# Will this change to a Trainium2 kernel pass its check?

The kernel runs 3 model parts in a row (vith, stable3, phimoe) on the 8 cores of one Trainium2 chip. It is written with Tile and Bass and kept as a source tree under src/, which a build step joins into one file. The check builds it, runs it in the instruction-level simulator with the race detector on, and compares the outputs with a reference. The source before the change passes.

## The change

~~~diff
--- a/src/common/sections.py
+++ b/src/common/sections.py
@@ -1,7 +1,7 @@
 TILES = {
     "vith": (
         "eye low lowT one_row sel sel2 cols colf eps st mv rcp upper one_all zero b_qkv row_qkv bcol_a hT xn xn2 w_raw w_qkv xs qk v "
-        "qkT P w_o w_up w_down own b_o b_down xo got mix mT h2 h2T x1 all2 h2r hid0 hid1 part0 part1 part2 inbox y0 n1 nT row3 "
+        "qkT P w_o w_up w_down own b_o b_down got mix mT h2 h2T x1 all2 h2r hid0 hid1 part0 part1 part2 inbox y0 n1 nT row3 "
         "bcol rows4 angles raw3 w3 tmp3 alln hn w_o3 gates gates_f chosen chosen_b count route pick pick_g place_b slot places gates_all "
         "chosen_all w_gate0 w_gate1 w_gate1b w_upm cs sn qk3 v3 mix3 "
     ).split(),
--- a/src/common/sems.py
+++ b/src/common/sems.py
@@ -10,7 +10,7 @@
     "rp",
     "hn",
     "gate",
-    "xo",
+    "mth", "mtd", "bank", "bst", "x1c", "xo",
     "r_mix", "r_h20", "r_h20b", "r_h21", "r_h22",
     "r_in0", "r_in1", "r_in2", "r_in3", "r_in2b", "r_in3b", "r_m", "r_m2",
     "r_n1", "r_n2", "r_h", "r_res",
--- a/src/vith/finish.py
+++ b/src/vith/finish.py
@@ -8,7 +8,7 @@
     u = GROUPS[g]
     rows = slice(32 * u, 32 * u + 32)
     k.pe.wait_ge(s.cst_d, 2)
-    k.dve.wait_ge(s.xo, 2)
+    k.dve.wait_ge(s.xo, 1)
     add, out = (lambda c, x=x: x[rows, 320 * c : 320 * c + 320] for x in (T.x1, T.y0))
     sel = T.sel if g else T.sel2
     return fold(k, d, T.inbox[:, 1 - g % 2], 0, 320, (s.r_in0, s.r_in1)[g % 2], 2 * GAIN * (g // 2 + 1), add, out, sel)
--- a/src/vith/norm2.py
+++ b/src/vith/norm2.py
@@ -4,22 +4,35 @@
 from src.common.stream import N
 from src.common.types import OP
 from src.vith.config import GROUPS
+from src.vith.out_proj import bank
 ROWS = slice(0, 96)
 BY_ACT = 6
-def part(k, n, cols, after_d):
-    k.dve.wait_ge(k.s.d_free, after_d)
-    return norm.part(k, n, k.t.x1[:], ROWS, 1280, range(cols.start // 320, cols.stop // 320))
-def rows(k, n, last):
+def rows(k, n, d):
+    s, T, act, dve = k.s, k.t, k.act, k.dve
+    for b in range(4):
+        dve.wait_ge(*((s.d_full, d + b // 2 + 1) if b % 2 else (s.bank, b // 2 + 1)))
+        last = dve.bn_stats(T.st[ROWS, n % 3, b, :], bank(k, d, b))
+        if b < 3:
+            last.then_inc(s.bst, 1)
+        act.wait_ge(*((s.bst, b + 1) if b < 3 else (s.n_st, n + 1)))
+        act.copy(T.x1[:, 320 * b : 320 * b + 320], bank(k, d, b)).then_inc(s.x1c, 1)
     norm.root(k, n, ROWS, last)
-    norm.center(k, n, k.t.x1[:], ROWS, k.t.h2[:])
-def add_bias(k, n):
+    mv = T.mv[ROWS, n % 3]
+    dve.wait_ge(s.n_rs, n + 1)
+    dve.wait_ge(s.x1c, 4)
+    slots = [k.pd[(d + u) % 2][ROWS] for u in range(2)]
+    for lo, m, src, done in ((0, 2, slots[0][:, :, :320], s.d_free), (640, 1, slots[1][:, :1, :320], s.n_xn), (960, 1, slots[1][:, 1:, :320], s.d_free)):
+        out = T.h2[:, lo : lo + 320 * m].rearrange("p (b n) -> p b n", b=m)
+        dve.tensor_scalar(out, src, mv[:, 0:1], mv[:, 2:3], OP.subtract, OP.mult).then_inc(done, 1)
+def add_bias(k, after_d):
     s, T, pool = k.s, k.t, k.pool
     pool.wait_ge(s.ld[N["b_down"] % 16], 16 * (N["b_down"] // 16 + 1))
-    pool.wait_ge(s.n_xn, n + 1)
+    pool.wait_ge(s.x1c, 4)
+    pool.wait_ge(s.d_free, after_d)
     pool.tensor_tensor(T.x1[:], T.x1[:], T.b_down[:], OP.add).then_inc(s.xo, 1)
-def columns(k, n, a, d):
+def columns(k, a, d, after_d):
     s, T, pe = k.s, k.t, k.pe
-    pe.wait_ge(s.n_xn, n + 1)
+    pe.wait_ge(s.d_free, after_d)
     halves = blocks(k.pa[a % 2], 4, 96), blocks(k.pd[d % 2], 6, 96)
     pe.wait_ge(s.a_free, max(a - 1, 0))
     flip(k, halves[0], T.h2[:], ROWS, range(4), 10).then_inc(s.a_full, 1)
@@ -31,9 +44,9 @@
     k.dve.wait_ge(s.d_full, d + 1)
     k.dve.tensor_copy(out[:, 4:], halves[1]).then_inc(s.d_free, 1)
     return a + 1, d + 1
-def send_first(k, n):
+def send_first(k, after_d):
     s, lo = k.s, 32 * GROUPS[0]
-    k.pool.wait_ge(s.n_xn, n + 1)
+    k.pool.wait_ge(s.d_free, after_d)
     for i, (recv, sent) in enumerate(((s.r_h20, s.t_h20), (s.r_h20b, s.t_h2))):
         push(k, k.t.h2r[:, i], k.t.h2[lo + i : lo + 32 : 2, :], recv, sent, repeat="R p n -> S (R p) n")
 def send(k, after_a, after_d):
--- a/src/vith/order.py
+++ b/src/vith/order.py
@@ -79,7 +79,6 @@
     a = project(a)
     a = columns(4, a)
     a = columns(5, a)
-    out_proj.add_bias(k, flipped[5])
     return a, d
 def attention(k, a, d):
     cols, held = a, None
@@ -126,24 +125,23 @@
     out_proj.send_mix(k, 1, d)
     for j in range(2):
         weights.combine(k, j)
-    a = weights.bias(k, a)
-    a, d = out_proj.flip_mix(k, a, d)
-    warm.keep_d(k, d, k.t.qkT[:, 0, :512], 2)
-    after = a, d
-    for cols in (slice(0, 640), slice(640, 960), slice(960, 1280)):
-        d = out_proj.project(k, cols, d, *after)
-        last = norm2.part(k, 6, cols, d)
+    warm.keep_d(k, d, k.t.qkT[:, 0, :512], 3)
+    out_proj.seed(k, d)
+    a = out_proj.flip_mix(k, a)
+    normed = out_proj.project(k, d, a)
+    norm2.rows(k, 6, d)
+    d = normed
     phimoe_load.first(k, d)
-    norm2.rows(k, 6, last)
-    norm2.send_first(k, 6)
+    norm2.send_first(k, normed)
     d = prep.hidden_bias(k, d)
-    a, d = norm2.columns(k, 6, a, d)
+    a, d = norm2.columns(k, a, d, normed)
     norm2.send(k, a, d)
-    norm2.add_bias(k, 6)
+    norm2.add_bias(k, normed)
     prep.scale_up(k)
     warm.table(k, FN.Gelu_apprx_tanh)
+    a = weights.bias(k, a)
     some = k.t.raw3[:, 0, 0].rearrange("p j c -> p (j c)")[:, :512]
-    warm.keep_d(k, d, some, 8)
+    warm.keep_d(k, d, some, 3)
     a, d = norm2.first_columns(k, 0, a, d)
     k.pe.wait_ge(k.s.a_free, a - 1)
     for _ in range(3):
--- a/src/vith/out_proj.py
+++ b/src/vith/out_proj.py
@@ -1,49 +1,43 @@
 from src.common.exchange import GAIN, push
 from src.common.flip import blocks, flip
 from src.common.stream import N
-from src.common.types import OP
 ROWS = slice(0, 96)
-def add_bias(k, after_a):
-    s, T, pool = k.s, k.t, k.pool
+def bank(k, d, b):
+    return k.pd[(d + b // 2) % 2][ROWS, b % 2, :320]
+def seed(k, d):
+    s, T, pe = k.s, k.t, k.pe
     for n in ("b_o", *(f"own{i}" for i in range(6))):
-        pool.wait_ge(s.ld[N[n] % 16], 16 * (N[n] // 16 + 1))
-    pool.wait_ge(s.n_xn, 6)
-    pool.wait_ge(s.a_full, after_a)
-    pool.wait_ge(s.wsv, 1)
-    pool.tensor_tensor(T.xo[:], T.own[:], T.b_o[:], OP.add).then_inc(s.xo, 1)
+        pe.wait_ge(s.ld[N[n] % 16], 16 * (N[n] // 16 + 1))
+    pe.wait_ge(s.d_free, d)
+    for b in range(4):
+        for x in (T.own, T.b_o):
+            pe.matmul(bank(k, d, b), T.eye[ROWS, ROWS], x[:, 320 * b : 320 * b + 320], start=x is T.own, stop=False)
 def send_mix(k, u, after_d):
     k.pool.wait_ge(k.s.hello, GAIN)
     k.pool.wait_ge(k.s.d_free, after_d)
     push(k, k.t.got[48 * u : 48 * u + 48], k.t.mix[:, 3 * u : 3 * u + 3], k.s.r_mix, k.s.t_mix, rearrange="R (S p) t c -> S (t p) R c")
-def flip_mix(k, a, d):
+def flip_mix(k, a):
     s, T, pe = k.s, k.t, k.pe
-    src = T.got[:].rearrange("p r c -> p (r c)")
+    src, slot = T.got[:].rearrange("p r c -> p (r c)"), k.pa[a % 2]
     pe.wait_ge(s.r_mix, 2 * GAIN)
-    halves = blocks(k.pa[a % 2], 5, 96), blocks(k.pd[d % 2], 5, 96)
+    halves = [blocks(slot[:, u : u + 1], 5, 96) for u in range(2)]
     pe.wait_ge(s.a_free, max(a - 1, 0))
-    flip(k, halves[0], src, ROWS, range(5), 10).then_inc(s.a_full, 1)
-    pe.wait_ge(s.d_free, max(d - 1, 0))
-    flip(k, halves[1], src, ROWS, range(5, 10), 10).then_inc(s.d_full, 1)
-    k.act.wait_ge(s.a_full, a + 1)
+    flip(k, halves[0], src, ROWS, range(5), 10).then_inc(s.mth, 1)
+    flip(k, halves[1], src, ROWS, range(5, 10), 10).then_inc(s.a_full, 1)
+    k.act.wait_ge(s.mth, 1)
     k.act.copy(T.mT[:, :5], halves[0]).then_inc(s.a_free, 1)
-    k.dve.wait_ge(s.d_full, d + 1)
-    k.dve.tensor_copy(T.mT[:, 5:], halves[1]).then_inc(s.d_free, 1)
-    return a + 1, d + 1
-def project(k, cols, d, after_a, after_d):
+    k.dve.wait_ge(s.a_full, a + 1)
+    k.dve.tensor_copy(T.mT[:, 5:], halves[1]).then_inc(s.mtd, 1)
+    return a + 1
+def project(k, d, after_a):
     s, T, pe = k.s, k.t, k.pe
-    ps, n = k.pd[d % 2], (cols.stop - cols.start) // 320
     pe.wait_ge(s.a_free, after_a)
-    pe.wait_ge(s.d_free, max(d - 1, after_d))
+    pe.wait_ge(s.mtd, 1)
     for w in ("w_o0", "w_o1"):
         pe.wait_ge(s.ld[N[w] % 16], 16 * (N[w] // 16 + 1))
-    for u in range(n):
-        lo = cols.start + u * 320
+    for b in range(4):
         for j in range(10):
-            op = pe.matmul(ps[ROWS, u, :320], T.mT[:, j, :], T.w_o[:, j, lo : lo + 320], start=j == 0, stop=j == 9)
-    op.then_inc(s.d_full, 1)
-    k.dve.wait_ge(s.xo, 1)
-    k.dve.wait_ge(s.d_full, d + 1)
-    x1, xo = (x[:, cols].rearrange("p (u n) -> p u n", u=n) for x in (T.x1, T.xo))
-    k.dve.tensor_tensor(x1, ps[ROWS, :n, :320], xo, OP.add).then_inc(s.d_free, 1)
-    return d + 1
+            op = pe.matmul(bank(k, d, b), T.mT[:, j, :], T.w_o[:, j, 320 * b : 320 * b + 320], start=False, stop=j == 9)
+        op.then_inc(s.d_full if b % 2 else s.bank, 1)
+    return d + 2
 
--- a/src/vith/plan.py
+++ b/src/vith/plan.py
@@ -19,7 +19,6 @@
     "own": (165376, (96, 1280), BF, 0, 2),
     "b_o": (205696, (96, 1280), BF, 0, 2),
     "b_down": (208256, (96, 1280), BF, 0, 3),
-    "xo": (190336, (96, 1280), F32, 1, 2),
     "got": (167936, (96, 8, 160), BF, 1, 2),
     "mix": (170496, (128, 6, 160), BF, 1, 2),
     "mT": (172416, (128, 10, 96), BF, 2, 2),
~~~

## Review

The diff moves the residual and bias sum from Pool into PE matmuls in PSUM, drops tile xo, and rewrites norm2.rows around bank, bst and x1c. Opening the order of calls first: what stands before and after the hunk at line 126 of src/vith/order.py?

~~~text
$ cat -n src/vith/order.py | sed -n '84,163p'
84	def attention(k, a, d):
85	    cols, held = a, None
86	    def ring(k, a):
87	        return k.pa[a % 2], max(a - 1, cols)
88	    def value_rows(t, a):
89	        return qkv.project(k, "v", t, a, bias, ring)
90	    for i in range(2):
91	        d = attend.row_max(k, 0, i, d, cols)
92	    a = bias = prep.bias_row(k, "v", a, ring)
93	    a = value_rows(0, a)
94	    d = scored = attend.row_max(k, 0, 2, d, cols)
95	    a = value_rows(1, a)
96	    for n in range(4):
97	        if n < 3:
98	            d = attend.row_max(k, n + 1, 0, d, cols)
99	        if n < 2:
100	            a = held = value_rows((2, 5)[n], a)
101	        d = lifted = attend.lift_part(k, n, d, scored)
102	        if n < 3:
103	            d = attend.row_max(k, n + 1, 1, d, cols)
104	        else:
105	            warm.keep_d(k, d, k.t.qkT[:, 0, :512], 2)
106	        a = attend.weights(k, n, 0, a, lifted)
107	        if n == 3:
108	            a = attend.weights(k, n, 1, a, lifted)
109	        if n:
110	            d = attend.values(k, n - 1, d, held)
111	            if n == 2:
112	                out_proj.send_mix(k, 0, d)
113	        else:
114	            a = value_rows(3, a)
115	        if n < 3:
116	            d = scored = attend.row_max(k, n + 1, 2, d, cols)
117	        for j in range(1 + (n == 3), 3):
118	            a = attend.weights(k, n, j, a, lifted)
119	            if n == 0 and j == 1:
120	                a = value_rows(4, a)
121	        held = a
122	    warm.keep_d(k, d, k.t.qkT[:, 0, :512], 5)
123	    d = attend.values(k, 3, d, held)
124	    return a, d
125	def owner(k, a, d):
126	    out_proj.send_mix(k, 1, d)
127	    for j in range(2):
128	        weights.combine(k, j)
129	    a = weights.bias(k, a)
130	    a, d = out_proj.flip_mix(k, a, d)
131	    warm.keep_d(k, d, k.t.qkT[:, 0, :512], 2)
132	    after = a, d
133	    for cols in (slice(0, 640), slice(640, 960), slice(960, 1280)):
134	        d = out_proj.project(k, cols, d, *after)
135	        last = norm2.part(k, 6, cols, d)
136	    phimoe_load.first(k, d)
137	    norm2.rows(k, 6, last)
138	    norm2.send_first(k, 6)
139	    d = prep.hidden_bias(k, d)
140	    a, d = norm2.columns(k, 6, a, d)
141	    norm2.send(k, a, d)
142	    norm2.add_bias(k, 6)
143	    prep.scale_up(k)
144	    warm.table(k, FN.Gelu_apprx_tanh)
145	    some = k.t.raw3[:, 0, 0].rearrange("p j c -> p (j c)")[:, :512]
146	    warm.keep_d(k, d, some, 8)
147	    a, d = norm2.first_columns(k, 0, a, d)
148	    k.pe.wait_ge(k.s.a_free, a - 1)
149	    for _ in range(3):
150	        k.pe.matmul(k.pa[a % 2][:, 0, :], k.t.eye[:], some, start=True, stop=True)
151	    return a, d
152	def fold(k, g, d):
153	    d = finish.fold_group(k, g, d)
154	    finish.give_credit(k, g, d)
155	    return d
156	def mlp_groups(k, a, d, y0):
157	    blocks, held = (a, d), []
158	    for i in range(2):
159	        for f in range(HID):
160	            a = mlp.up(k, 0, GROUPS[0], f, a, i, blocks)
161	            if i == 0 and f == 2:
162	                a, d = second = norm2.first_columns(k, 1, a, d)
163	            if i and f in (1, 3):
~~~

The lines show the old order: weights.bias, flip_mix, three projections, norm2.rows, then hidden_bias and columns. Hazards named: norm2.rows calls norm.root with last but drops norm.center, so counts n_st, n_rs, n_xn, d_free and the PSUM slots need tracing. Who increments and waits on these semaphores, on xo, wsv, and on st and mv in src/?

~~~text
$ grep -rnE '\.(n_st|n_rs|n_xn|xo|wsv|st|mv|bst|bank)\b' src
src/common/norm.py:5:        op = k.dve.bn_stats(k.t.st[rows, n % 3, i, :], x[:, i * w : (i + 1) * w])
src/common/norm.py:9:        op = k.dve.bn_stats(k.t.st[rows, n % 3, i, :], x[:, cols])
src/common/norm.py:13:    st, mv = k.t.st[rows, n % 3, :pieces], k.t.mv[rows, n % 3]
src/common/norm.py:14:    last.then_inc(s.n_st, 1)
src/common/norm.py:15:    dve.wait_ge(s.n_st, n + 1)
src/common/norm.py:18:    mv = k.t.mv[:, n % 3]
src/common/norm.py:21:    k.pool.tensor_tensor(mv[:, 2:3], mv[:, 3:4], k.t.eps[:, 1:2], OP.pow).then_inc(s.n_rs, 1)
src/common/norm.py:23:    mv = k.t.mv[rows, n % 3]
src/common/norm.py:24:    k.dve.wait_ge(k.s.n_rs, n + 1)
src/common/norm.py:25:    k.dve.tensor_scalar(out, x, mv[:, 0:1], mv[:, 2:3], OP.subtract, OP.mult).then_inc(k.s.n_xn, 1)
src/common/warm.py:12:    k.act.activation(k.t.mv[:, 0, 7:8], k.t.eps[:, 0:1], fn)
src/vith/norm2.py:18:    pool.wait_ge(s.n_xn, n + 1)
src/vith/norm2.py:19:    pool.tensor_tensor(T.x1[:], T.x1[:], T.b_down[:], OP.add).then_inc(s.xo, 1)
src/vith/norm2.py:22:    pe.wait_ge(s.n_xn, n + 1)
src/vith/norm2.py:36:    k.pool.wait_ge(s.n_xn, n + 1)
src/vith/order.py:69:    prep.scale_weights(k, k.dve, "v", range(10), k.s.wsv)
src/vith/finish.py:11:    k.dve.wait_ge(s.xo, 2)
src/vith/finish.py:38:    k.pe.wait_ge(s.n_xn, n + 1)
src/vith/out_proj.py:10:    pool.wait_ge(s.n_xn, 6)
src/vith/out_proj.py:12:    pool.wait_ge(s.wsv, 1)
src/vith/out_proj.py:13:    pool.tensor_tensor(T.xo[:], T.own[:], T.b_o[:], OP.add).then_inc(s.xo, 1)
src/vith/out_proj.py:44:    k.dve.wait_ge(s.xo, 1)
src/vith/out_proj.py:46:    x1, xo = (x[:, cols].rearrange("p (u n) -> p u n", u=n) for x in (T.x1, T.xo))
src/vith/embed.py:22:    pe.wait_ge(s.n_xn, t + 1)
src/vith/qkv.py:11:        pe.wait_ge(s.wsc if part == "qk" else s.wsv, 2 if part == "qk" else 1)
src/phimoe/norm.py:16:    k.pool.wait_ge(k.s.n_xn, n + 1)
~~~

The grep showed n_st incremented at src/common/norm.py line 14, n_rs at 21, n_xn at 25; waits on n_xn also in finish.py 38 and phimoe/norm.py 16. In the new rows, the last bn_stats is passed to norm.root, and act waits n_st before that function attaches an increment. Where does root attach it, and what separates bn_aggr from later readers?

~~~text
$ cat -n src/common/norm.py | sed -n '1,40p'
1	from src.common.types import EPS, OP
2	def part(k, n, x, rows, width, quarters):
3	    w = width // 4
4	    for i in quarters:
5	        op = k.dve.bn_stats(k.t.st[rows, n % 3, i, :], x[:, i * w : (i + 1) * w])
6	    return op
7	def whole(k, n, x, rows):
8	    for i, cols in enumerate((slice(0, 512), slice(512, 1024), slice(1024, 1280))):
9	        op = k.dve.bn_stats(k.t.st[rows, n % 3, i, :], x[:, cols])
10	    return op
11	def root(k, n, rows, last, pieces=4):
12	    s, dve = k.s, k.dve
13	    st, mv = k.t.st[rows, n % 3, :pieces], k.t.mv[rows, n % 3]
14	    last.then_inc(s.n_st, 1)
15	    dve.wait_ge(s.n_st, n + 1)
16	    dve.bn_aggr(mv[:, 0:2], st[:]).then_inc(s.n_ag, 1)
17	    k.pool.wait_ge(s.n_ag, n + 1)
18	    mv = k.t.mv[:, n % 3]
19	    k.pool.tensor_tensor(mv[:, 3:4], mv[:, 1:2], k.t.eps[:, 0:1], OP.add).then_inc(s.n_sd, 1)
20	    k.pool.wait_ge(s.n_sd, n + 1)
21	    k.pool.tensor_tensor(mv[:, 2:3], mv[:, 3:4], k.t.eps[:, 1:2], OP.pow).then_inc(s.n_rs, 1)
22	def center(k, n, x, rows, out):
23	    mv = k.t.mv[rows, n % 3]
24	    k.dve.wait_ge(k.s.n_rs, n + 1)
25	    k.dve.tensor_scalar(out, x, mv[:, 0:1], mv[:, 2:3], OP.subtract, OP.mult).then_inc(k.s.n_xn, 1)
~~~

The lines show root attaches n_st to the last bn_stats, and DVE waits for it, so n_st reaches 7 with the fourth bank's statistics. New hazard: d_free now also means that h2 is complete, so another increment could meet the wait for normed. Which lines of src/ increment or wait on d_free?

~~~text
$ grep -rnE 'd_free|def hidden_bias|def (keep_d|first|bias|combine)\b' src
src/stable3/order.py:74:def first(k, a, d, y0):
src/stable3/order.py:96:        k.dve.wait_ge(k.s.d_free, d)
src/stable3/finish.py:6:    eng, copy, free, full, ring = ((k.dve, k.dve.tensor_copy, s.d_free, s.d_full, k.pd), (k.act, k.act.copy, s.a_free, s.a_full, k.pa))[h]
src/stable3/finish.py:36:    k.pool.wait_ge(k.s.d_free, after_d)
src/stable3/weights.py:4:def combine(k, j):
src/stable3/weights.py:22:def bias(k, a):
src/stable3/out_proj.py:7:    pe.wait_ge(s.d_free, after_d)
src/stable3/out_proj.py:17:    eng, free, full, ps = ((k.act, s.a_free, s.a_full, k.pa), (k.dve, s.d_free, s.d_full, k.pd))[ring]
src/stable3/out_proj.py:45:    k.pool.wait_ge(s.d_free, after_d)
src/stable3/attend.py:24:    k.pe.wait_ge(k.s.d_free, after_d)
src/stable3/attend.py:36:    pe.wait_ge(s.d_free, max(d - 1, 0))
src/stable3/qkv.py:28:    free, full, ring = (s.d_free, s.d_full, k.pd) if by else (s.a_free, s.a_full, k.pa)
src/common/warm.py:6:def keep_d(k, d, data, count):
src/common/warm.py:7:    k.pe.wait_ge(k.s.d_free, max(d - 1, 0))
src/common/sections.py:27:    return {use: tiles(k, name) for use in ((k.s.a_full, a), (k.s.a_free, a), (k.s.d_full, d), (k.s.d_free, d))}
src/common/fold.py:14:    pe.wait_ge(s.d_free, max(d - 1, 0))
src/common/fold.py:19:    op.then_inc(s.d_free, 1)
src/common/sems.py:3:    "d_full", "d_free",
src/common/softmax.py:8:    k.pe.wait_ge(s.d_free, max(d - 1, 0))
src/common/softmax.py:11:    k.dve.tensor_reduce(out, scores, axis, OP.max, negate=True).then_inc(s.d_free, 1)
src/common/softmax.py:15:    k.pe.wait_ge(s.d_free, after)
src/common/softmax.py:20:    k.dve.tensor_copy(out, moved).then_inc(s.d_free, 1)
src/common/softmax.py:37:    dve.tensor_tensor(out, sums[:, :, :80], r.unsqueeze(2).to_broadcast([128, count, 80]), OP.mult).then_inc(s.d_free, 1)
src/vith/norm2.py:10:    k.dve.wait_ge(k.s.d_free, after_d)
src/vith/norm2.py:26:    pe.wait_ge(s.d_free, max(d - 1, 0))
src/vith/norm2.py:32:    k.dve.tensor_copy(out[:, 4:], halves[1]).then_inc(s.d_free, 1)
src/vith/norm2.py:43:    k.pool.wait_ge(s.d_free, after_d)
src/vith/norm2.py:54:        (BY_ACT, 1, 10 - BY_ACT, k.dve.tensor_copy, k.dve, s.d_free, s.d_full, d, k.pd[d % 2]),
src/vith/mlp.py:22:            pe.wait_ge((s.a_free, s.d_free)[j > 0], held[j > 0])
src/vith/mlp.py:37:        eng, free, full, n, ring = ((k.act, s.a_free, s.a_full, a, k.pa), (k.dve, s.d_free, s.d_full, d, k.pd))[c]
src/vith/mlp.py:59:    k.pool.wait_ge(s.d_free, after_d)
src/vith/finish.py:16:    k.pool.wait_ge(k.s.d_free, after_d)
src/vith/finish.py:20:    k.pool.wait_ge(k.s.d_free, after_d)
src/vith/finish.py:28:    k.dve.wait_ge(k.s.d_free, after_d)
src/vith/finish.py:39:    k.pe.wait_ge(s.d_free, max(d - 1, 0))
src/vith/finish.py:42:    k.dve.tensor_copy(T.nT[:, g], out).then_inc(s.d_free, 1)
src/vith/finish.py:43:    k.pool.wait_ge(s.d_free, d + 1)
src/vith/out_proj.py:16:    k.pool.wait_ge(k.s.d_free, after_d)
src/vith/out_proj.py:25:    pe.wait_ge(s.d_free, max(d - 1, 0))
src/vith/out_proj.py:30:    k.dve.tensor_copy(T.mT[:, 5:], halves[1]).then_inc(s.d_free, 1)
(69 lines in all)
~~~

That list was cut at 40 of 69 lines, so it did not show the hidden_bias code; src/vith/out_proj.py and norm2.py increments of d_free there are on DVE. Following hidden_bias from src/vith/order.py line 139: which engine increments d_free in src/vith/prep.py?

~~~text
$ grep -rnE 'd_free|d_full|a_free|a_full|def |bcol_a|\.sel\b|b_o\b|own' src/vith/prep.py
7:def to_float(k, lo, hi, last, count):
11:def scale_weights(k, eng, part, js, sem):
22:def bias_columns(k):
25:    k.dve.tensor_copy(k.t.bcol_a[:, :, 0], k.t.cols[:, lo : lo + 10])
26:def bias_row(k, part, a, ring=deep):
33:    pe.wait_ge(s.a_free, free)
36:        pe.matmul(slot[rows, 0, :n], t.bcol_a[:, j, :], t.w_raw[:, PARTS[part], j], start=j < 4, stop=j > 5 and j != 8)
38:    pe.matmul(slot[:32, 0, :n], t.eye[:1, :32], b, start=False, stop=True).then_inc(s.a_full, 1)
39:    act.wait_ge(s.a_full, a + 1)
40:    act.copy(t.row_qkv[:, PARTS[part]].rearrange("p s n -> p (s n)"), slot[:, 0, :n]).then_inc(s.a_free, 1)
42:def hidden_bias(k, d):
47:    pe.wait_ge(s.d_free, max(d - 1, 0))
52:    op.then_inc(s.d_full, 1)
53:    dve.wait_ge(s.d_full, d + 1)
55:    dve.tensor_tensor(b_up, sums, b_up, OP.add).then_inc(s.d_free, 1)
57:def scale_up(k):
~~~

Lines 47 to 55 of src/vith/prep.py show hidden_bias increments d_free on DVE, the same queue as the three tensor_scalar of the new rows, so that hazard rests on DVE order. Memory next: own and b_o are now read by PE in seed after send_mix. Which tiles of src/vith/plan.py lie at their bytes, and in which phases?

~~~text
$ cat -n src/vith/plan.py | sed -n '1,80p'
1	from src.common.types import BF, F32
2	TENSORS = {
3	    "b_qkv": (2848, (1, 3, 160), BF, 0, 0),
4	    "row_qkv": (3808, (128, 3, 160), BF, 0, 0),
5	    "bcol_a": (4768, (128, 10, 32), BF, 0, 0),
6	    "hT": (16384, (128, 10, 768), BF, 0, 0),
7	    "xn": (31744, (128, 2, 1280), BF, 0, 0),
8	    "xn2": (71840, (128, 1280), BF, 0, 0),
9	    "w_raw": (44544, (128, 3, 10, 160), BF, 0, 0),
10	    "w_qkv": (54144, (128, 3, 10, 160), BF, 0, 0),
11	    "xs": (190336, (128, 6, 1280), BF, 0, 0),
12	    "qk": (36864, (128, 6, 4, 128), BF, 0, 1),
13	    "v": (63744, (128, 6, 2, 81), BF, 0, 1),
14	    "qkT": (65696, (128, 4, 768), BF, 0, 1),
15	    "P": (16384, (128, 2, 6, 768), BF, 1, 1),
16	    "w_o": (75776, (128, 10, 1280), BF, 0, 2),
17	    "w_up": (139776, (128, 10, 640), BF, 0, 4),
18	    "w_down": (152576, (128, 5, 1280), BF, 0, 4),
19	    "own": (165376, (96, 1280), BF, 0, 2),
20	    "b_o": (205696, (96, 1280), BF, 0, 2),
21	    "b_down": (208256, (96, 1280), BF, 0, 3),
22	    "xo": (190336, (96, 1280), F32, 1, 2),
23	    "got": (167936, (96, 8, 160), BF, 1, 2),
24	    "mix": (170496, (128, 6, 160), BF, 1, 2),
25	    "mT": (172416, (128, 10, 96), BF, 2, 2),
26	    "h2": (174336, (96, 1280), BF, 2, 2),
27	    "h2T": (176896, (128, 3, 10, 2, 16), BF, 2, 4),
28	    "x1": (178816, (96, 1280), F32, 2, 6),
29	    "all2": (16384, (128, 3, 8, 10, 2, 16), BF, 2, 4),
30	    "h2r": (183936, (128, 2, 1280), BF, 2, 3),
31	    "hid0": (50944, (128, 5, 256), BF, 3, 4),
32	    "hid1": (53504, (128, 5, 256), BF, 3, 4),
33	    "part0": (56064, (128, 1280), BF, 3, 4),
34	    "part1": (58624, (128, 1280), BF, 3, 6),
35	    "part2": (61184, (128, 1280), BF, 3, 6),
36	    "inbox": (64256, (128, 2, 2, 1280), BF, 3, 6),
37	    "y0": (183936, (96, 1280), BF, 4, 8),
38	    "n1": (186496, (96, 1280), BF, 4, 5),
39	    "nT": (189056, (128, 2, 10, 32), BF, 3, 6),
40	}
41	FIRST = ["x0a", "x0b", "x1", "w_q", "w_k", "b_q", "b_k", "x2", "x3", "x4", "x5", "w_v", "b_v", "g_a", "b_a"]
42	SECOND = [f"own{t}" for t in range(6)] + ["g_m", "b_m", "b_up", "b_o", "b_down"]
43	W_O = ["w_o0", "w_o1"]
44	THIRD = ["w_up", "w_down"]
~~~

src/vith/plan.py shows own at 165376 (2560 bytes, to got at 167936), b_o from 205696 to b_down at 208256, both marked to phase 2, and xo in phases 1 to 2. Next, from the diff hunk in src/common/sections.py: how are tiles and semaphores bound there?

~~~text
$ cat -n src/common/sections.py | sed -n '1,75p'
1	TILES = {
2	    "vith": (
3	        "eye low lowT one_row sel sel2 cols colf eps st mv rcp upper one_all zero b_qkv row_qkv bcol_a hT xn xn2 w_raw w_qkv xs qk v "
4	        "qkT P w_o w_up w_down own b_o b_down xo got mix mT h2 h2T x1 all2 h2r hid0 hid1 part0 part1 part2 inbox y0 n1 nT row3 "
5	        "bcol rows4 angles raw3 w3 tmp3 alln hn w_o3 gates gates_f chosen chosen_b count route pick pick_g place_b slot places gates_all "
6	        "chosen_all w_gate0 w_gate1 w_gate1b w_upm cs sn qk3 v3 mix3 "
7	    ).split(),
8	    "first": (
9	        "eye low lowT sel eps st mv rcp x1 inbox y0 n1 nT row3 rows4 w3 alln hn w_o3 w_upm cs sn P3a0 P3a1 P3b0 P3b1 part3 "
10	        "qkT3 qk3 v3 mix3 inbox3 mT3 rot turn w_dn_a0 w_dn_b "
11	    ).split(),
12	    "second": (
13	        "eye low lowT sel eps st mv rcp y0 row3 rows4 w3 hn w_o3 cs sn P3a0 P3a1 P3b0 P3b1 part3 y1 qkT3 qk3 v3 mix3 inbox3 "
14	        "mT3 rot turn h hall res slot places backs "
15	    ).split(),
16	    "third": (
17	        "eye sel colf y0 slot pick w_gate0 w_gate1 w_gate1b w_upm inbox3 w_dn_b w_dn_a0 w_dn_a1 hall y1b hid_rows sg hid4 hxT yx backs "
18	        "res inbox4 y2 "
19	    ).split(),
20	}
21	def tiles(k, name):
22	    return [getattr(k.t, n)[:] for n in TILES[name]] + [p[:] for p in k.pa + k.pd]
23	def marked(k, name, mark):
24	    k.pe.sem_inc(mark, 1)
25	    return {(mark, 1): tiles(k, name)}
26	def finished(k, name, a, d):
27	    return {use: tiles(k, name) for use in ((k.s.a_full, a), (k.s.a_free, a), (k.s.d_full, d), (k.s.d_free, d))}
~~~

src/common/sections.py shows lists of tiles, an increment of a mark on PE and end counts; it did not show a rule on the order of wait and increment. Still open: who overwrites own, b_o, and the bytes xo held. phimoe_load is called from src/vith/order.py line 136 after the projections. Which lines name it, and which tiles are placed at 165376, 190336 or 205696 onward?

~~~text
$ grep -rnE 'phimoe_load|\((16[5-9]|19[0-9]|20[0-9]|18[89])[0-9]{3}, \(|def first\(|def sweep|"(bcol|raw3|w3|row3|rows4|tmp3|st|mv|eye)": \(' src
src/stable3/order.py:5:from src.phimoe import load as phimoe_load
src/stable3/order.py:74:def first(k, a, d, y0):
src/stable3/order.py:86:    phimoe_load.middle_b(k)
src/stable3/order.py:88:    phimoe_load.late_b(k, d)
src/stable3/order.py:89:    phimoe_load.late_a0(k)
src/stable3/plan.py:3:    "row3": (9856, (128, 2, 480), BF, 2, 7),
src/stable3/plan.py:4:    "bcol": (11776, (128, 20, 32), BF, 0, 2),
src/stable3/plan.py:8:    "raw3": (101376, (128, 3, 2, 10, 320), BF, 0, 3),
src/stable3/plan.py:9:    "w3": (31744, (128, 10, 3, 320), BF, 2, 7),
src/stable3/plan.py:10:    "tmp3": (195456, (128, 2, 960), F32, 2, 3),
src/stable3/plan.py:11:    "alln": (190336, (128, 2, 8, 10, 32), BF, 4, 6),
src/stable3/plan.py:12:    "hn": (200576, (128, 10, 512), BF, 4, 7),
src/stable3/plan.py:25:    "inbox3": (165376, (128, 2, 2560), BF, 5, 9),
src/common/consts.py:4:    "eye": (0, (128, 128), BF, 0, 8),
src/common/consts.py:8:    "rows4": (13760, (128, 128), BF, 0, 8),
src/common/consts.py:14:    "st": (1920, (128, 3, 4, 6), F32, 0, 8),
src/common/consts.py:15:    "mv": (2208, (128, 3, 8), F32, 0, 8),
src/vith/order.py:4:from src.phimoe import load as phimoe_load
src/vith/order.py:20:    phimoe_load.early(k)
src/vith/order.py:136:    phimoe_load.first(k, d)
src/vith/order.py:167:    phimoe_load.middle(k, a)
src/vith/plan.py:11:    "xs": (190336, (128, 6, 1280), BF, 0, 0),
src/vith/plan.py:19:    "own": (165376, (96, 1280), BF, 0, 2),
src/vith/plan.py:20:    "b_o": (205696, (96, 1280), BF, 0, 2),
src/vith/plan.py:21:    "b_down": (208256, (96, 1280), BF, 0, 3),
src/vith/plan.py:22:    "xo": (190336, (96, 1280), F32, 1, 2),
src/vith/plan.py:23:    "got": (167936, (96, 8, 160), BF, 1, 2),
src/vith/plan.py:39:    "nT": (189056, (128, 2, 10, 32), BF, 3, 6),
src/vith/load.py:10:def first(k):
src/phimoe/plan.py:23:    "w_dn_a0": (190336, (128, 2, 2048), BF, 7, 8),
src/phimoe/plan.py:33:    "inbox4": (200576, (128, 2, 8, 128), BF, 8, 9),
src/phimoe/plan.py:35:    "y2": (199552, (128, 2, 2, 128), BF, 8, 9),
src/phimoe/load.py:18:def first(k, after_d):
~~~

Among the later placements printed are inbox3 at 165376 (phase 5), alln (phase 4) and w_dn_a0 (phase 7) at 190336, and hn at 200576 (phase 4), which spans the bytes of b_o; all come after own, b_o and xo. The d_free grep printed combine and bias in src/stable3/weights.py, and the diff moves bias behind norm2.add_bias. Which slots, counts and tiles do combine and bias use, and does anything before the new position need their result?

~~~text
$ cat -n src/stable3/weights.py | sed -n '1,60p'
1	from src.common.consts import COLS, col
2	from src.common.stream import N
3	from src.common.types import FN, OP
4	def combine(k, j):
5	    s, T, act, dve = k.s, k.t, k.act, k.dve
6	    if j == 0:
7	        act.wait_ge(s.colf, 3)
8	        for n in ("q0", "k0", "v0"):
9	            act.wait_ge(s.ld[N[n] % 16], 16 * (N[n] // 16 + 1))
10	        for n in ("q1", "k1", "v1"):
11	            dve.wait_ge(s.ld[N[n] % 16], 16 * (N[n] // 16 + 1))
12	    act.wait_ge(s.cb_d, max(j - 1, 0))
13	    tmp = T.tmp3[:, j % 2].rearrange("p (s c) -> p s c", s=3)
14	    act.activation(tmp, T.raw3[:, :, 0, j, :], FN.Copy, scale=col(k, "g_s", j)).then_inc(s.cb_a, 1)
15	    dve.wait_ge(s.cb_a, j + 1)
16	    dve.scalar_tensor_tensor(T.w3[:, j], T.raw3[:, :, 1, j, :], col(k, "g_s", 10 + j), tmp, OP.mult, OP.add).then_inc(s.cb_d, 1)
17	def bias_columns(k):
18	    n = N["b_s"]
19	    k.dve.wait_ge(k.s.ld[n % 16], 16 * (n // 16 + 1))
20	    lo = COLS["b_s"][0]
21	    k.dve.tensor_copy(k.t.bcol[:, :, 0], k.t.cols[:, lo : lo + 20])
22	def bias(k, a):
23	    s, T, pe, act, slot = k.s, k.t, k.pe, k.act, k.pa[a % 2]
24	    pe.wait_ge(s.colf, 3)
25	    for n in ("q0", "q1", "k0", "k1", "v0", "v1"):
26	        pe.wait_ge(s.ld[N[n] % 16], 16 * (N[n] // 16 + 1))
27	    pe.wait_ge(s.a_free, max(a - 1, 0))
28	    for b in range(2):
29	        for n in range(20):
30	            rows = slice(32 * (n % 4), 32 * (n % 4) + 32)
31	            op = pe.matmul(slot[rows, b, :480], T.bcol[:, n, :], T.raw3[:, :, n // 10, n % 10, b * 160 : b * 160 + 160], start=n < 4, stop=n >= 16)
32	    op.then_inc(s.a_full, 1)
33	    act.wait_ge(s.a_full, a + 1)
34	    act.copy(T.row3[:], slot[:, :, :480]).then_inc(s.a_free, 1)
35	    return a + 1
~~~

Lines 22 to 35 of src/stable3/weights.py show bias reads bcol and raw3 on PE, and ACT writes row3; neither combine nor the new hunks read row3 in the lines printed. Open from the diff: flip_mix now passes one bank of a pa slot to blocks. What view do blocks and flip in src/common/flip.py make of it?

~~~text
$ grep -rnE . src/common/flip.py
1:from src.common.types import BF
2:def blocks(slot, n, width):
3:    return slot[:, 0, : n * width // 2].bitcast(BF).rearrange("p (n w) -> p n w", n=n)
4:def flip(k, out, src, rows, js, n):
5:    for i, j in enumerate(js):
6:        op = k.pe.transpose(out[:, i, :], src[rows, j::n], k.t.eye[rows, rows])
7:    return op
~~~

Open from the diff as well: five semaphores join the list in src/common/sems.py, and a name might repeat there. What does src/common/sems.py hold in full?

~~~text
$ grep -rnE . src/common/sems.py
1:NAMES = (
2:    "a_full", "a_free",
3:    "d_full", "d_free",
4:    "mark_v", "mark_f", "mark_s",
5:    "cst", "cst_d",
6:    "colf", "wsc", "wsv", "wup",
7:    "n_st", "n_ag", "n_sd", "n_rs", "n_xn",
8:    "rv",
9:    "cb_a", "cb_d",
10:    "rp",
11:    "hn",
12:    "gate",
13:    "xo",
14:    "r_mix", "r_h20", "r_h20b", "r_h21", "r_h22",
15:    "r_in0", "r_in1", "r_in2", "r_in3", "r_in2b", "r_in3b", "r_m", "r_m2",
16:    "r_n1", "r_n2", "r_h", "r_res",
17:    "r_y00", "r_y01", "r_y02", "r_y10", "r_y11", "r_y12", "r_y20", "r_y21",
18:    "t_mix", "t_h20", "t_h2", "t_n", "t_h", "t_y", "t_cr",
19:    "t_p0", "t_p1", "t_p2", "t_q0", "t_q1", "t_m",
20:    "cr0", "cr2", "cr3", "hello",
21:)
~~~

blocks takes bank 0 of the slot it is given, 240 of its float columns for five blocks of 96, so u picks bank u; src/common/sems.py lists names, none equal to the five new ones. Open from weights.bias and its late bcol read: who reads row3 and bcol, which tiles lie at 9000 to 13999, and where is raw3 read or written?

~~~text
$ grep -rnE '[.](bcol|row3|raw3|own|b_o)\b|": \((9|1[0-3])[0-9]{3}, |def first\(k, after_d\)|"(raw3|own|b_o|bcol|row3)"' src
src/stable3/plan.py:3:    "row3": (9856, (128, 2, 480), BF, 2, 7),
src/stable3/plan.py:4:    "bcol": (11776, (128, 20, 32), BF, 0, 2),
src/stable3/plan.py:8:    "raw3": (101376, (128, 3, 2, 10, 320), BF, 0, 3),
src/stable3/weights.py:14:    act.activation(tmp, T.raw3[:, :, 0, j, :], FN.Copy, scale=col(k, "g_s", j)).then_inc(s.cb_a, 1)
src/stable3/weights.py:16:    dve.scalar_tensor_tensor(T.w3[:, j], T.raw3[:, :, 1, j, :], col(k, "g_s", 10 + j), tmp, OP.mult, OP.add).then_inc(s.cb_d, 1)
src/stable3/weights.py:21:    k.dve.tensor_copy(k.t.bcol[:, :, 0], k.t.cols[:, lo : lo + 20])
src/stable3/weights.py:31:            op = pe.matmul(slot[rows, b, :480], T.bcol[:, n, :], T.raw3[:, :, n // 10, n % 10, b * 160 : b * 160 + 160], start=n < 4, stop=n >= 16)
src/stable3/weights.py:34:    act.copy(T.row3[:], slot[:, :, :480]).then_inc(s.a_free, 1)
src/stable3/load.py:14:            load(k, f"{n}{h}", t.raw3[:, i, h], I[f"stable3_w_{n}"][h * 1280 : h * 1280 + 1280, :].rearrange("(p j) n -> p j n", p=128))
src/stable3/qkv.py:41:        op = pe.matmul(slot[:, u, :320], T.rows4[:], T.row3[:, :, x * 160 : x * 160 + 160], start=False, stop=True)
src/common/consts.py:8:    "rows4": (13760, (128, 128), BF, 0, 8),
src/common/consts.py:39:    dve.memset(t.bcol[:], 0.0)
src/vith/order.py:145:    some = k.t.raw3[:, 0, 0].rearrange("p j c -> p (j c)")[:, :512]
src/vith/plan.py:19:    "own": (165376, (96, 1280), BF, 0, 2),
src/vith/plan.py:20:    "b_o": (205696, (96, 1280), BF, 0, 2),
src/vith/plan.py:42:SECOND = [f"own{t}" for t in range(6)] + ["g_m", "b_m", "b_up", "b_o", "b_down"]
src/vith/out_proj.py:8:    for n in ("b_o", *(f"own{i}" for i in range(6))):
src/vith/out_proj.py:13:    pool.tensor_tensor(T.xo[:], T.own[:], T.b_o[:], OP.add).then_inc(s.xo, 1)
src/vith/load.py:37:        load(k, f"own{x}", t.own[x * 16 : x * 16 + 16, :], I["vith_x"][bass.ds(k.pid * 16 + 128 * x, 16), :])
src/vith/load.py:41:    for n in ("b_o", "b_down"):
src/phimoe/plan.py:8:    "gates_f": (11808, (128, 4), F32, 4, 8),
src/phimoe/plan.py:9:    "chosen": (11840, (128, 4), F32, 4, 8),
src/phimoe/plan.py:10:    "chosen_b": (11872, (128, 4), BF, 4, 8),
src/phimoe/plan.py:11:    "count": (11904, (128, 1), mybir.dt.int32, 4, 8),
src/phimoe/plan.py:12:    "route": (11936, (128, 72), F32, 4, 8),
src/phimoe/plan.py:13:    "pick": (12224, (128, 2, 128), BF, 4, 8),
src/phimoe/plan.py:14:    "pick_g": (12736, (128, 2, 128), BF, 4, 8),
src/phimoe/plan.py:15:    "place_b": (13248, (128, 2, 16), BF, 4, 8),
src/phimoe/plan.py:16:    "slot": (13312, (128, 2), F32, 4, 9),
src/phimoe/load.py:18:def first(k, after_d):
src/build.py:67:        self.own = bound(n for n in self.tree.body if n not in self.drop)
src/build.py:71:        if name in self.own:
src/build.py:93:            if not local(n.id) and (n.id in self.own or n.id in self.names):
src/build.py:110:        if isinstance(n, (ast.FunctionDef, ast.AsyncFunctionDef, ast.ClassDef)) and not local(n.name) and n.name in self.own:
~~~

The last lines show row3 read by src/stable3/qkv.py line 41, and the phase 4 tiles at bcol's bytes placed in src/phimoe/plan.py; the body of the phimoe load stays unread. Engine-order completion inside DVE, the semaphore limit in lib/ and that load's queue stay open. Does the changed kernel pass the check, with the slot counts and waits found consistent?

## Verdict

1. The change seeds four PSUM banks with own and b_o, adds the projection there, takes statistics from PSUM, and lets ACT copy x1 out. Before, DVE added xo and d_free freed each slot.
2. Statistics: bst orders ACT behind DVE for banks 0 to 2. For bank 3, norm.py line 14 puts n_st on the last bn_stats, so ACT's wait for 7 is met; line 15 waits the same before bn_aggr.
3. Slots: project adds two to d_full and returns d + 2; the new rows adds two to d_free, and one to n_xn as before. DVE waits for x1c 4 before these, so a freed slot has also been copied by ACT.
4. Risk that weighs most: d_free reaching normed early. hidden_bias may start after the first tensor_scalar, but its increment (prep.py line 55) is on DVE behind all three. The middle write to h2 is covered only by DVE order, likely enough.
5. flip_mix: blocks takes bank u of the slot; PE waits for a_free and mtd before project, so mT is complete and the slot read.
6. Memory: own ends at 167936 where got begins; b_o ends where b_down begins. bcol's later sharers are phase 4, likely after bias.
7. xo is now incremented once and finish.py waits for 1. Open: the body of phimoe_load.first, called with normed, and the semaphore limit; both likely harmless.

Forecast: passes.

## The check

~~~text
tile_stack_vith_stable3_phimoe.py: 45 modules, 1947 lines
Relative error of output 0 in the simulator: 3.501e-03
Relative error of output 1 in the simulator: 5.018e-03
Relative error of output 2 in the simulator: 6.046e-03
1 passed
~~~

## What the pass rests on

The check passed, so the counts and waits held in the simulator, though the output does not say which one mattered. The wait for x1c 4 in norm2.rows is the candidate: ACT reads the pd slots while d_free comes from DVE. Which bytes of slot pd[d % 2] does hidden_bias in src/vith/prep.py write on PE, and after which waits?

~~~text
$ cat -n src/vith/prep.py | sed -n '40,64p'
40	    act.copy(t.row_qkv[:, PARTS[part]].rearrange("p s n -> p (s n)"), slot[:, 0, :n]).then_inc(s.a_free, 1)
41	    return a + 1
42	def hidden_bias(k, d):
43	    s, T, pe, dve = k.s, k.t, k.pe, k.dve
44	    sums, lo = k.pd[d % 2][:, 0, :HID], COLS["b_m"][0]
45	    pe.wait_ge(s.ld[N["w_up"] % 16], 16 * (N["w_up"] // 16 + 1))
46	    pe.wait_ge(s.colf, 2)
47	    pe.wait_ge(s.d_free, max(d - 1, 0))
48	    for j in range(KT):
49	        for f in range(HID):
50	            start = j == f == 0
51	            op = pe.matmul(sums[:, f : f + 1], T.w_up[:, j, f::HID], T.cols[:, lo + j : lo + j + 1], start=start, stop=j == KT - 1, skip_group_check=True)
52	    op.then_inc(s.d_full, 1)
53	    dve.wait_ge(s.d_full, d + 1)
54	    b_up = T.colf[:, COLS["b_up"][0] : COLS["b_up"][0] + HID]
55	    dve.tensor_tensor(b_up, sums, b_up, OP.add).then_inc(s.d_free, 1)
56	    return d + 1
57	def scale_up(k):
58	    for j in range(KT):
59	        op = k.dve.tensor_scalar(k.t.w_up[:, j], k.t.w_up[:, j], col(k, "g_m", j), None, OP.mult)
60	    op.then_inc(k.s.wup, 1)
~~~

The same candidate needs the new source of src/vith/norm2.py as it now stands. What do the changed rows, add_bias and columns look like there, and does another wait on PE or DVE cover the ACT copies before the slots are written again?

~~~text
$ cat -n src/vith/norm2.py | sed -n '1,55p'
1	from src.common import norm
2	from src.common.exchange import GAIN, push
3	from src.common.flip import blocks, flip
4	from src.common.stream import N
5	from src.common.types import OP
6	from src.vith.config import GROUPS
7	from src.vith.out_proj import bank
8	ROWS = slice(0, 96)
9	BY_ACT = 6
10	def rows(k, n, d):
11	    s, T, act, dve = k.s, k.t, k.act, k.dve
12	    for b in range(4):
13	        dve.wait_ge(*((s.d_full, d + b // 2 + 1) if b % 2 else (s.bank, b // 2 + 1)))
14	        last = dve.bn_stats(T.st[ROWS, n % 3, b, :], bank(k, d, b))
15	        if b < 3:
16	            last.then_inc(s.bst, 1)
17	        act.wait_ge(*((s.bst, b + 1) if b < 3 else (s.n_st, n + 1)))
18	        act.copy(T.x1[:, 320 * b : 320 * b + 320], bank(k, d, b)).then_inc(s.x1c, 1)
19	    norm.root(k, n, ROWS, last)
20	    mv = T.mv[ROWS, n % 3]
21	    dve.wait_ge(s.n_rs, n + 1)
22	    dve.wait_ge(s.x1c, 4)
23	    slots = [k.pd[(d + u) % 2][ROWS] for u in range(2)]
24	    for lo, m, src, done in ((0, 2, slots[0][:, :, :320], s.d_free), (640, 1, slots[1][:, :1, :320], s.n_xn), (960, 1, slots[1][:, 1:, :320], s.d_free)):
25	        out = T.h2[:, lo : lo + 320 * m].rearrange("p (b n) -> p b n", b=m)
26	        dve.tensor_scalar(out, src, mv[:, 0:1], mv[:, 2:3], OP.subtract, OP.mult).then_inc(done, 1)
27	def add_bias(k, after_d):
28	    s, T, pool = k.s, k.t, k.pool
29	    pool.wait_ge(s.ld[N["b_down"] % 16], 16 * (N["b_down"] // 16 + 1))
30	    pool.wait_ge(s.x1c, 4)
31	    pool.wait_ge(s.d_free, after_d)
32	    pool.tensor_tensor(T.x1[:], T.x1[:], T.b_down[:], OP.add).then_inc(s.xo, 1)
33	def columns(k, a, d, after_d):
34	    s, T, pe = k.s, k.t, k.pe
35	    pe.wait_ge(s.d_free, after_d)
36	    halves = blocks(k.pa[a % 2], 4, 96), blocks(k.pd[d % 2], 6, 96)
37	    pe.wait_ge(s.a_free, max(a - 1, 0))
38	    flip(k, halves[0], T.h2[:], ROWS, range(4), 10).then_inc(s.a_full, 1)
39	    pe.wait_ge(s.d_free, max(d - 1, 0))
40	    flip(k, halves[1], T.h2[:], ROWS, range(4, 10), 10).then_inc(s.d_full, 1)
41	    out, halves = T.h2T[:].rearrange("p u j i q -> p j u (i q)"), [x.rearrange("p j (u n) -> p j u n", u=3) for x in halves]
42	    k.act.wait_ge(s.a_full, a + 1)
43	    k.act.copy(out[:, :4], halves[0]).then_inc(s.a_free, 1)
44	    k.dve.wait_ge(s.d_full, d + 1)
45	    k.dve.tensor_copy(out[:, 4:], halves[1]).then_inc(s.d_free, 1)
46	    return a + 1, d + 1
47	def send_first(k, after_d):
48	    s, lo = k.s, 32 * GROUPS[0]
49	    k.pool.wait_ge(s.d_free, after_d)
50	    for i, (recv, sent) in enumerate(((s.r_h20, s.t_h20), (s.r_h20b, s.t_h2))):
51	        push(k, k.t.h2r[:, i], k.t.h2[lo + i : lo + 32 : 2, :], recv, sent, repeat="R p n -> S (R p) n")
52	def send(k, after_a, after_d):
53	    s, T = k.s, k.t
54	    k.pool.wait_ge(s.r_h20b, GAIN)
55	    k.pool.wait_ge(s.a_free, after_a)
~~~

A missing wait may show in the check through the race detector, and nothing printed so far says whether that tracks PSUM. Which files and lines of lib/concourse define or raise RaceCondition, and do they mention PSUM or a write after a read?

~~~text
$ grep -rnE 'RaceCondition|race_detect|detect_race|write.after.read|WAR\b' lib/concourse
(library or docs, not printed)
~~~

The listing pointed to lib/concourse/race_detector.pyi, lines 41 to 54, which define RaceCondition, SemaphoreRace and a kind for PSUM bank conflicts. In src/vith/norm2.py line 22 DVE waits for all ACT copies before it reads the same banks at line 26. Does the stub say that two reads of one PSUM bank by different engines are a conflict?

~~~text
$ cat -n lib/concourse/race_detector.pyi | sed -n '36,60p'
(library or docs, not printed)
~~~

The stub says yes: unordered accesses of two engines to one PSUM bank and quadrant are a conflict, reads included. Line 22 of src/vith/norm2.py is the wait that puts the four ACT copies of line 18 before the DVE reads of line 26; the n_rs chain in norm.py lines 14 to 21 holds DVE and Pool. What does the check report without line 22?

In src/vith/norm2.py, line 22 makes DVE wait for the four ACT copies of line 18, which read the same PSUM banks that DVE reads at line 26. The n_rs wait before it rests on DVE and Pool only, so ACT is left out. Line 22 also keeps d_free from handing the slots to PE while ACT still reads. Without it, the ACT copy and the DVE tensor_scalar are unordered in one bank, so the race detector should raise PsumBankConflict, likely at the first tensor_scalar, even though both only read.

~~~diff
--- a/src/vith/norm2.py
+++ b/src/vith/norm2.py
@@ -19,7 +19,6 @@
     norm.root(k, n, ROWS, last)
     mv = T.mv[ROWS, n % 3]
     dve.wait_ge(s.n_rs, n + 1)
-    dve.wait_ge(s.x1c, 4)
     slots = [k.pd[(d + u) % 2][ROWS] for u in range(2)]
     for lo, m, src, done in ((0, 2, slots[0][:, :, :320], s.d_free), (640, 1, slots[1][:, :1, :320], s.n_xn), (960, 1, slots[1][:, 1:, :320], s.d_free)):
         out = T.h2[:, lo : lo + 320 * m].rearrange("p (b n) -> p b n", b=m)
~~~

The build should succeed, and the simulator's race detector should stop the run with PsumBankConflict between the ACT copy at line 18 and the DVE tensor_scalar of src/vith/norm2.py, now at line 25.

~~~text
tile_stack_vith_stable3_phimoe.py: 45 modules, 1946 lines
E   concourse.bass_interp.WorkerRaceCondition: Worker process crashed during simulation: 1 (exit code 1), 2 (exit code 1), 3 (exit code 1), 4 (exit code 1), 5 (exit code 1), 6 (exit code 1), 7 (exit code 1), 8 (exit code 1)
E   Worker 1 raised bass_rust.PsumBankConflict: PSUM bank conflict (core 0): DVE READ(pd0) and the earlier Activation READ(pd0) both use PSUM bank 4, partitions 0-31, and nothing orders them: the earlier instruction is Activation instruction #53 and engine DVE is only synchronized with Activation instructions through #52. Two engines may not access one 2048-byte PSUM bank within the same 32-partition quadrant at the same time, reads included and whether or not their bytes overlap (here partitions 0-95 on Activation and 0-95 on DVE): the bank is one single-ported RAM per partition and the hardware does not arbitrate. On trn2 the NEFF runs to completion and NRT reports TRAINIUM_NC_ERROR_TYPE_PSUM_COLLISION (NRT_EXEC_COMPLETED_WITH_ERR, code 1004), a colliding read can return corrupted data and a colliding Activation or DVE write is mostly dropped; measured for every pairing of a PE write, an Activation read or write and a DVE read or write in one block, clean across quadrants and across banks. Order the two with a semaphore wait, or put them on different banks. (neuron-cc's scheduler f
E   Prior Instruction I-1303 : ACT TensorCopy wait:S[bst]>=1 out=[dt.float32@timed_kernel/x1_134_set:[[1280, 96], [1, 320]]] in=[dt.float32@pd0_set:[[1024, 96], [1, 320]]]  update:S[x1c]++1 layer=timed_kernel
E   Current Instruction I-1323 : DVE TensorScalarPtr wait:S[n_rs]>=7 out=[dt.bfloat16@timed_kernel/h2_132_set:[[1280, 96], [1, 640]]] in=[dt.float32@pd0_set:[[1024, 96], [512, 2], [1, 320]], dt.float32@timed_kernel/mv_105_set:[[24, 96], [1, 1]], dt.float32@timed_kernel/mv_105_set+2:[[24, 96], [1, 1]]] op0=AluOpType.subtract reverse0=False op1=AluOpType.mult reverse1=False apply_transpose=False is_tensor_scalar_addr=False is_scalar_tensor_tensor=False is_tensor_tensor_scan=False negate_second_output=False  update:S[d_free]++1 layer=timed_kernel
E   Prior READ AP: PhysicalAccessPattern(ap=[[1024, 96], [1, 320]], offset=0, dtype=dt.float32, dynamic_ap_info=None, memref='pd0', memsetref='pd0_set', shape_register=None, bass_ap=None)
E   Current READ AP: PhysicalAccessPattern(ap=[[1024, 96], [512, 2], [1, 320]], offset=0, dtype=dt.float32, dynamic_ap_info=None, memref='pd0', memsetref='pd0_set', shape_register=None, bass_ap=None)
E   Prior Instruction Traceback:
E     File "test_sim_stack_vith_stable3_phimoe.py", line 1161, in test_tile_stack_vith_stable3_phimoe
E       _rtest()
E     File "test_sim_stack_vith_stable3_phimoe.py", line 867, in test_tile_stack_vith_stable3_phimoe
E       _ret = tile_stack_vith_stable3_phimoe_kernel(tc, ins, outs)
E     File "src/main.py:13, in tile_stack_vith_stable3_phimoe_kernel
E       schedule__run(common_kernel__open_kernel(tc, ins, outs))
E     File "src/schedule.py:32, in schedule__run
E       a, d = vith_order__owner(k, a, d)
E     File "src/vith/order.py:132, in vith_order__owner
E       vith_norm2__rows(k, 6, d)
E     File "src/vith/norm2.py:18, in vith_norm2__rows
E       act.copy(T.x1[:, 320 * b : 320 * b + 320], vith_out_proj__bank(k, d, b)).then_inc(s.x1c, 1)
E   Current Instruction Traceback:
E     File "test_sim_stack_vith_stable3_phimoe.py", line 1161, in test_tile_stack_vith_stable3_phimoe
E       _rtest()
E     File "test_sim_stack_vith_stable3_phimoe.py", line 867, in test_tile_stack_vith_stable3_phimoe
E       _ret = tile_stack_vith_stable3_phimoe_kernel(tc, ins, outs)
E     File "src/main.py:13, in tile_stack_vith_stable3_phimoe_kernel
E       schedule__run(common_kernel__open_kernel(tc, ins, outs))
E     File "src/schedule.py:32, in schedule__run
E       a, d = vith_order__owner(k, a, d)
E     File "src/vith/order.py:132, in vith_order__owner
E       vith_norm2__rows(k, 6, d)
E     File "src/vith/norm2.py:25, in vith_norm2__rows
E       dve.tensor_scalar(out, src, mv[:, 0:1], mv[:, 2:3], common_types__OP.subtract, common_types__OP.mult).then_inc(done, 1)
E   (The other workers' errors are in this exception's `raised`, and on stderr.)
1 failed
~~~

## Why

In src/vith/norm2.py, ACT copies the four projection banks to x1 at line 18, and DVE reads them again at line 26 to write h2. Line 22, DVE's wait for x1c 4, puts those copies first; the n_rs chain in src/common/norm.py runs through DVE and Pool. With line 22 the check passed. Without it, PsumBankConflict named an ACT copy and the DVE TensorScalarPtr, both reads of pd0 in bank 4. The runs do not isolate the other waits, such as bst, n_st and mtd, or the d_free handover to PE.

In these runs, ACT's copies and DVE's later normalising reads of the projection banks passed with a semaphore wait between them and failed without it; the earlier source normalised from x1, into which DVE had added the projection from PSUM.

Read before the verdict: src/vith/order.py:84-163, src/common/norm.py:1-40, src/vith/plan.py:1-80, src/common/sections.py:1-75, src/stable3/weights.py:1-60.
